# Will this change to a Trainium2 kernel pass its check?

The kernel runs 3 model parts in a row (ast, owsm, falcon3) on the 8 cores of one Trainium2 chip. It is written with Tile and Bass and kept as a source tree under src/, which a build step joins into one file. The check builds it, runs it in the instruction-level simulator with the race detector on, and compares the outputs with a reference. The source before the change passes.

## The change

~~~diff
--- a/src/ast/config.py
+++ b/src/ast/config.py
@@ -1,7 +1,7 @@
 LAYERS, D, KT, FF = 2, 768, 6, 3072
 Q, HALF = 320, 40
 Q_TILES = ((0, 107), (107, 107), (214, 106))
-LOADS = [("a0up5", "a1oB"), ("a1down2", "out0")]
+LOADS = [("a0up5", "a1oB"), ("a1down3", "in3")]
 EXCHANGES = ["gather_a0a", "gather_a0b", "scatter_a0", "gather_a1a", "gather_a1b", "scatter_a1", "y0"]
 TURN_BANKS, OUT_BANKS, BACK_BANKS, UP_BANKS, BIAS_BANK, WARM_BANK = (4, 5), (0, 1), (4, 5), (2, 3, 6, 7), 7, 6
 WARM_NORM, WARM_GATHER, WARM_SCATTER, WARM_FEED = 10, (6, 11), 6, 5
--- a/src/falcon3/config.py
+++ b/src/falcon3/config.py
@@ -1,6 +1,6 @@
 N, FIRST, KT, XT, HID = 96, 544, 16, 8, 8
 EXCHANGES = ["gather_f", "y1", "scatter_f", "result"]
 TURN_BANKS, GATE_BANKS, UP_BANKS, DOWN_BANKS, SUM_BANK, WARM_BANK = (4, 5), (0, 2), (1, 3), (4, 5, 6, 7), 0, 7
-WARM_GATHER = 18, 20
+WARM_GATHER = 18, 26
 LAST = "fdown3"
 
--- a/src/schedule.py
+++ b/src/schedule.py
@@ -74,15 +74,16 @@
         y0.store(outs[0])
         with section(s, "branches"):
             mark = owsm_layer.branches(s, *marks, made)
-        with section(s, "hidden", [y1.done()]):
-            got = falcon_norm.send(s, mark)
-            y1.send([got])
-            hid = hidden.run(s, falcon_norm.gain(s, got))
+        with section(s, "hidden"):
+            hid = hidden.run(s, falcon_norm.gain(s, falcon_norm.send(s, mark)))
+        with section(s, "down", [y1.done()]):
+            y1.send(hid)
             res = down.residual(s, y1.rows, y1.got)
             y1.arrive()
+            got = down.run(s, hid)
         y1.store(outs[1])
-        with section(s, "down"):
-            s.sp.wait(down.finish(s, down.run(s, hid), res))
+        with section(s, "finish"):
+            s.sp.wait(down.finish(s, got, res))
             s.exchange.settle()
         nc.sync.dma_start(out=outs[2][:, :], in_=a["fout"][0:96].rearrange("t r c -> t (r c)"))
 
~~~

## Review

The diff moves y1.send, down.residual and y1.arrive from section "hidden" to section "down" in src/schedule.py and changes LOADS in src/ast/config.py. Which objects are y0, y1, s and section in src/schedule.py, and what order surrounds the changed hunk?

~~~text
$ cat -n src/schedule.py | sed -n '1,80p'
1	from src.ast import config as ast_config
2	from src.ast import layer as ast_layer
3	from src.ast import norm as ast_norm
4	from src.ast import plan as ast_plan
5	from src.common import setup
6	from src.common.arena import BF, T
7	from src.common.exchange import CORES, Exchange
8	from src.common.section import section
9	from src.common.state import State
10	from src.common.stream import Stream
11	from src.falcon3 import config as falcon_config
12	from src.falcon3 import down, hidden
13	from src.falcon3 import norm as falcon_norm
14	from src.falcon3 import plan as falcon_plan
15	from src.owsm import config as owsm_config
16	from src.owsm import edges
17	from src.owsm import layer as owsm_layer
18	from src.owsm import norm as owsm_norm
19	from src.owsm import plan as owsm_plan
20	from src.owsm import positions
21	from src.owsm import taps
22	class Result:
23	    def __init__(self, s, name, width):
24	        self.s, self.name, self.width = s, name, width
25	        self.rows, self.home = s.nc.dram_tensor(name, [640, width], BF, addr_space="Shared"), s.tc.alloc_semaphore(name + "_home")
26	    def send(self, after):
27	        self.got, gone = self.s.exchange.gather(self.name, self.rows[:, :], self.s.a["y_bf"][0:T, 0:self.width], "R t d -> S (R t) d", after)
28	        self.s.free.give("y_bf", gone)
29	    def arrive(self):
30	        self.s.pool.wait(self.got)
31	        self.s.nc.gpsimd.drain().then_inc(self.home, 1)
32	    def done(self):
33	        return self.home, 1, [self.rows[:, :]]
34	    def store(self, out):
35	        s = self.s
36	        s.nc.sync.dma_start(out=out[:, :], in_=self.rows[:, :], max_dma_last_dim=2048, cond=s.core(s.sp) == 0)
37	def ast(s):
38	    x, loaded = s.a["y_bf"], setup.begin(s)
39	    halves = [(loaded, ast_norm.stats(s, x)(b, loaded)) for b in range(2)]
40	    clean, made, hankel = [], [], []
41	    def columns():
42	        for i, c in enumerate(s.cols[1:]):
43	            c.turn(s.ident, ast_config.TURN_BANKS[i])
44	        clean.append(edges.clear(s))
45	    def first():
46	        setup.rest(s)
47	        hankel.append(positions.load(s))
48	    def diagonals(l):
49	        made.append(taps.build(s, l, ast_config.LAYERS))
50	    def bias():
51	        s.toeplitz = positions.flip(s, hankel[0])
52	    def nothing():
53	        pass
54	    for l in range(ast_config.LAYERS):
55	        others = [bias if l else first, nothing if l else columns, lambda: diagonals(l)]
56	        each = owsm_norm.stats(s) if l == ast_config.LAYERS - 1 else ast_norm.stats(s, s.a["x"])
57	        halves = ast_layer.run(s, l, x, halves, others, each)
58	        x = s.a["x"]
59	    return halves, made[-1], clean[0]
60	def run(tc, ins, outs):
61	    s = State(tc, ins, outs)
62	    nc, a = s.nc, s.a
63	    y0, y1 = Result(s, "y0", 768), Result(s, "y1", 1024)
64	    names = ast_config.EXCHANGES + owsm_config.EXCHANGES + falcon_config.EXCHANGES
65	    shared = [a[n][:] for n in ("hall", "recv", "edges", "fall", "fgot", "fout")] + [y0.rows[:, :], y1.rows[:, :]]
66	    with nc.allow_low_precision("bf16 matmul operands"), tc.collective(replica_groups=CORES, shared_outs=shared, sems=2 * len(names)) as handle:
67	        s.exchange = Exchange(s, handle, names)
68	        pieces = ast_plan.pieces(ins) + owsm_plan.pieces(ins) + falcon_plan.pieces(ins)
69	        s.stream = Stream(tc, s.sp, s.pe, a.touch, pieces)
70	        with section(s, "ast"):
71	            mark, made, clean = ast(s)
72	        with section(s, "owsm", [y0.done()]):
73	            marks = owsm_layer.attention(s, mark, clean, y0)
74	        y0.store(outs[0])
75	        with section(s, "branches"):
76	            mark = owsm_layer.branches(s, *marks, made)
77	        with section(s, "hidden", [y1.done()]):
78	            got = falcon_norm.send(s, mark)
79	            y1.send([got])
80	            hid = hidden.run(s, falcon_norm.gain(s, got))
~~~

These lines show Result as the class behind y0 and y1, run's section order, and y1.send in section "hidden" taking falcon_norm.send's result; section comes from src/common/section.py. Lines past 80 were not shown. How does section use the done() triple, and where are LOADS, y_bf, free.give and WARM_GATHER used?

~~~text
$ grep -rnE 'LOADS|y_bf|free\.(give|take|ready|[a-z]+)\(|WARM_GATHER|def section|section\(|LAST\b|y1\.' src
src/schedule.py:27:        self.got, gone = self.s.exchange.gather(self.name, self.rows[:, :], self.s.a["y_bf"][0:T, 0:self.width], "R t d -> S (R t) d", after)
src/schedule.py:28:        self.s.free.give("y_bf", gone)
src/schedule.py:38:    x, loaded = s.a["y_bf"], setup.begin(s)
src/schedule.py:65:    shared = [a[n][:] for n in ("hall", "recv", "edges", "fall", "fgot", "fout")] + [y0.rows[:, :], y1.rows[:, :]]
src/schedule.py:70:        with section(s, "ast"):
src/schedule.py:72:        with section(s, "owsm", [y0.done()]):
src/schedule.py:75:        with section(s, "branches"):
src/schedule.py:77:        with section(s, "hidden", [y1.done()]):
src/schedule.py:79:            y1.send([got])
src/schedule.py:81:            res = down.residual(s, y1.rows, y1.got)
src/schedule.py:82:            y1.arrive()
src/schedule.py:83:        y1.store(outs[1])
src/schedule.py:84:        with section(s, "down"):
src/common/tokens.py:8:        s.free.take(s.pe, of=banks)
src/common/tokens.py:21:        out = a["y_bf"] if last else a["x"]
src/common/tokens.py:23:            s.free.take(s.dve, of=["y_bf"])
src/common/tokens.py:25:        s.free.take(s.dve, s.act, of=["yt"])
src/common/tokens.py:34:            s.free.give(self.banks[b], copied[b])
src/common/tokens.py:37:            s.free.take(s.pe, of=[self.back[b]])
src/common/tokens.py:45:            s.free.give(self.back[b], added)
src/common/tokens.py:47:        s.free.give("yt", turned)
src/common/norm.py:22:    s.free.take(v, of=["xhat"])
src/common/norm.py:29:        s.free.take(pe, of=[b])
src/common/norm.py:35:    s.free.give("xhat", mark)
src/common/warm.py:2:    s.free.take(s.pe, of=[bank])
src/common/section.py:3:def section(s, name, others=()):
src/common/arena.py:18:    ("stats", [P, 64], F32), ("small", [P, 64], F32), ("roots", [P, 16], BF), ("rootb", [P, 2, 320], BF), ("biases", [P, 16], F32), ("x", [P, 1024], F32), ("y_bf", [P, 1024], BF),
src/common/setup.py:11:    x.start(nc.sync.dma_start(out=a["y_bf"][0:T, 0:768], in_=ins["ast_x"][:, :]))
src/common/setup.py:24:    s.act.step(nc.scalar.copy(a["x"][0:T, 0:768], a["y_bf"][0:T, 0:768]))
src/common/vectors.py:39:        s.free.take(s.pe, of=[bank])
src/common/vectors.py:46:        s.free.give(bank, self.ready)
src/common/fold.py:6:    s.free.take(pe, of=[bank])
src/common/fold.py:15:    s.free.give(bank, done)
src/common/fold.py:19:    s.free.take(pe, of=[bank])
src/common/fold.py:27:    s.free.give(bank, done)
src/common/attention.py:20:        s.free.take(s.pe, of=SCORES[t % 2])
src/common/attention.py:38:            s.free.give(b, self.exp[t] if x.bias is None else self.top[t])
src/common/attention.py:42:        s.free.take(s.pe, of=[b])
src/common/attention.py:51:        s.free.give(b, self.copied[t])
src/common/attention.py:58:            s.free.take(s.pe, of=banks)
(114 lines in all)
~~~

The grep placed section in src/common/section.py line 3 and showed y_bf taken for DVE in src/common/tokens.py line 23, but cut off before LOADS and WARM_GATHER. src/common/section.py comes first: which waits does its third argument produce, and when does it open and close?

~~~text
$ cat -n src/common/section.py | sed -n '1,40p'
1	from contextlib import contextmanager
2	@contextmanager
3	def section(s, name, others=()):
4	    end, done, s.a.touched = s.tc.alloc_semaphore("end_" + name), {}, {}
5	    with s.tc.tile_critical(name=name, done=done):
6	        yield
7	        lines = (s.pe, s.act, s.dve, s.pool)
8	        for line in lines:
9	            line.eng.drain().then_inc(end, 1)
10	        for sem, value, tensors in others:
11	            done[(sem, value)] = list(tensors)
12	        done[(end, len(lines))] = [t[:] for t in (*s.a.touched.values(), s.a.psum)]
~~~

At its end, section lets PE, ACT, DVE and Pool each drain and add one to its end semaphore, and lists every touched tensor plus PSUM under that semaphore at 4; y1.done() adds y1_home. The uses of LOADS and WARM_GATHER, cut from the first grep, and the stream calls remain unseen. Where are LOADS, WARM_GATHER and the stream methods used?

~~~text
$ grep -rnE 'LOADS|WARM_GATHER|LAST\b|s\.stream|stream\.|touched' src
src/schedule.py:69:        s.stream = Stream(tc, s.sp, s.pe, a.touch, pieces)
src/common/section.py:4:    end, done, s.a.touched = s.tc.alloc_semaphore("end_" + name), {}, {}
src/common/section.py:12:        done[(end, len(lines))] = [t[:] for t in (*s.a.touched.values(), s.a.psum)]
src/common/arena.py:48:        self.touched = {}
src/common/arena.py:52:        return self.touched.setdefault(tensor.name, tensor)
src/common/setup.py:12:    s.stream.allow("a0qkv")
src/owsm/config.py:4:LOADS = ("mup0", "up1")
src/owsm/output.py:10:    marks = hidden.add_banks(s, ATT_BANKS, 4, lambda k, m: s.stream.get(f"oo{k // 4}")[:, k % 4, 128 * m:128 * m + 128], [recv[:, k, :] for k in range(KT)], n=WIN)
src/owsm/output.py:11:    s.stream.done("oo1", marks[-1])
src/owsm/layer.py:2:from src.owsm.config import LOADS
src/owsm/layer.py:10:    s.stream.allow(LOADS[0], unit_marks[0])
src/owsm/layer.py:20:    s.stream.allow(LOADS[1], s.exchange.left("scatter_o"))
src/owsm/mlp.py:32:    marks = hidden.add_banks(s, UP_BANKS, 4, lambda k, m: s.stream.get(f"mup{k // 2}")[:, k % 2, 128 * m:128 * m + 128], [a["hmine"][:, k, :] for k in range(KT)], ready)
src/owsm/mlp.py:33:    s.stream.done("mup3", marks[-1])
src/owsm/project.py:8:    nc, v, w = s.nc, s.dve, s.stream.get("oqkv", s.pe, s.dve)
src/owsm/project.py:26:    nc, a, pe, w = s.nc, s.a, s.pe, s.stream.get("oqkv")
src/owsm/project.py:63:        (b, j0, n), w = ((6, 0, 4), (7, 4, 1))[i], s.stream.get("oqkv")
src/owsm/project.py:76:            s.stream.done("oqkv", used)
src/owsm/unit.py:10:        return s.stream.get(f"in{k // 2}")[:, k % 2, at:at + n]
src/owsm/unit.py:23:    s.stream.done("in3", marks[-1])
src/owsm/merge.py:32:        w, rhs = s.stream.get(f"{weights}{k // 4}"), lhs[:, k, :]
src/owsm/merge.py:36:                s.stream.done(f"{weights}{k // 4}", s.pe.step(mm))
src/owsm/merge.py:40:    s.stream.done(f"{weights}{order[-1] // 4}", product.mark)
src/owsm/local.py:22:    marks = hidden.add_banks(s, LOC_BANKS, 4, lambda k, m: s.stream.get(f"out{k // 4}")[:, k % 4, 128 * m:128 * m + 128], [a["gated"][:, k, :] for k in range(KT)], ready, WIN)
src/owsm/local.py:23:    s.stream.done("out1", marks[-1])
src/ast/config.py:4:LOADS = [("a0up5", "a1oB"), ("a1down2", "out0")]
src/ast/config.py:7:WARM_NORM, WARM_GATHER, WARM_SCATTER, WARM_FEED = 10, (6, 11), 6, 5
src/ast/output.py:7:    wa, wb = s.stream.get(f"a{l}oA"), s.stream.get(f"a{l}oB")
src/ast/output.py:14:    s.stream.done(f"a{l}oB", product.mark)
src/ast/layer.py:2:from src.ast.config import LOADS
src/ast/layer.py:7:    s.stream.allow(LOADS[l][0], s.pe.last())
src/ast/layer.py:10:    s.stream.allow(LOADS[l][1], s.exchange.left(f"scatter_a{l}"))
src/ast/feed.py:18:        return s.stream.get(f"a{l}up{k}")[:, 128 * m:128 * m + 128]
src/ast/feed.py:20:    s.stream.done(f"a{l}up5", marks[-1])
src/ast/feed.py:30:        w, rhs = s.stream.get(f"a{l}down{k // 4}"), a["hidt"][:, k, :]
src/ast/feed.py:36:                s.stream.done(f"a{l}down{k // 4}", s.pe.step(mm))
src/ast/feed.py:40:    s.stream.done(f"a{l}down5", product.mark)
src/ast/project.py:3:from src.ast.config import BIAS_BANK, HALF, KT, Q, WARM_BANK, WARM_GATHER
src/ast/project.py:11:    w = s.stream.get(f"a{l}qkv", s.pe, s.dve)
src/ast/project.py:21:    nc, a, pe, w = s.nc, s.a, s.pe, s.stream.get(f"a{l}qkv")
(52 lines in all)
~~~

The grep showed src/ast/layer.py lines 7 and 10 passing LOADS entries to stream.allow, so the change alters up to which piece each of these calls allows loads; Stream is imported from src/common/stream.py. How do allow, get and done place pieces, and which wait guards a loaded range that older pieces still use?

~~~text
$ cat -n src/common/stream.py | sed -n '1,60p'
1	from src.common import arena
2	from src.common.order import Loads
3	LANES, SHORT = 3, 2048
4	class Piece:
5	    def __init__(self, name, shape, parts, late=False):
6	        self.name, self.shape, self.parts, self.late = name, shape, parts, late
7	        self.bytes = arena.size(shape, arena.BF)
8	def by_rows(name, src):
9	    k = src.shape[0] // 128
10	    return Piece(name, [128, k, src.shape[1]], [((slice(None), j), src[128 * j:128 * j + 128, :]) for j in range(k)])
11	class Stream:
12	    def __init__(self, tc, sp, pe, touch, pieces):
13	        self.nc, self.sp, self.pe, self.touch, self.pieces = tc.nc, sp, pe, touch, pieces
14	        self.lanes = [Loads(tc, f"lane{i}") for i in range(LANES)]
15	        self.index = {p.name: i for i, p in enumerate(pieces)}
16	        self.next, self.limit, self.gates, self.marks, self.used, self.tile, self.landed = 0, 0, {}, {}, [], {}, {}
17	        at, live = arena.RING, []
18	        for i, p in enumerate(pieces):
19	            if at + p.bytes > arena.END:
20	                at = arena.RING
21	            p.at, at = at, at + p.bytes
22	            p.need = max((j + 1 for j, q in live if q.at < p.at + p.bytes and p.at < q.at + q.bytes), default=0)
23	            live = [(j, q) for j, q in live if j >= p.need] + [(i, p)]
24	    def allow(self, last, *marks):
25	        self.gates[self.limit] = marks
26	        self.limit = self.index[last] + 1
27	        self.run()
28	    def run(self):
29	        while self.next < self.limit and self.pieces[self.next].need <= len(self.used):
30	            p, lane = self.pieces[self.next], self.lanes[self.next % LANES]
31	            self.sp.wait(lane.all(), *self.gates.pop(self.next, ()), *self.used[p.need - 1:p.need] if p.need else ())
32	            t = self.tile[p.name] = self.touch(self.nc.alloc_sbuf_tensor_at("w_" + p.name, p.shape, arena.BF, offset=p.at))
33	            for where, src in p.parts:
34	                lane.start(self.nc.sync.dma_start(out=t[where], in_=src, max_dma_last_dim=SHORT))
35	            self.landed[p.name] = lane.all()
36	            self.next += 1
37	    def get(self, name, *lines):
38	        for line in lines or (self.pe,):
39	            line.wait(self.landed[name])
40	        return self.touch(self.tile[name])
41	    def done(self, name, mark):
42	        last = self.index[name]
43	        for i in range(len(self.used), last + 1):
44	            if i == last or not self.pieces[i].late:
45	                self.marks.setdefault(i, mark)
46	        while len(self.used) in self.marks:
47	            self.used.append(max([self.marks[len(self.used)], *self.used[-1:]], key=lambda m: m[1]))
48	        self.run()
~~~

Stream assigns ring offsets in piece order, makes a load wait for the lane, gate and the last overlapping piece's mark, and issues it on SP; allow sets limit from the named index alone. What piece order do the plans give?

~~~text
$ grep -rnE 'Piece\(|by_rows\(|def pieces|RING|END\b|late|for l in range|return \[|^    pieces|\+ \[|^    \("' src
src/schedule.py:54:    for l in range(ast_config.LAYERS):
src/schedule.py:65:    shared = [a[n][:] for n in ("hall", "recv", "edges", "fall", "fgot", "fout")] + [y0.rows[:, :], y1.rows[:, :]]
src/common/norm.py:23:    return [v.step(nc.vector.tensor_scalar(s.a["xhat"][0:T, w * i:w * i + w], x[:, w * i:w * i + w], col(s, MEAN), col(s, ROOT), ALU.subtract, ALU.mult))
src/common/arena.py:3:BASE, END = 16512, 229344
src/common/arena.py:17:    ("ident", [P, P], BF), ("flip", [P, P], BF), ("cols", [P, 384], F32), ("cols16", [P, 32], BF), ("rows", [P, 1024], BF), ("qrows", [P, 640], BF),
src/common/arena.py:18:    ("stats", [P, 64], F32), ("small", [P, 64], F32), ("roots", [P, 16], BF), ("rootb", [P, 2, 320], BF), ("biases", [P, 16], F32), ("x", [P, 1024], F32), ("y_bf", [P, 1024], BF),
src/common/arena.py:19:    ("xhat", [P, 1024], BF), ("xmine", [P, 8 * T], BF), ("hmine", [P, 8, T], BF), ("yt", [P, 8, T], BF), ("hall", [P, C, 6 * T], BF), ("send", [P, 672], BF),
src/common/arena.py:20:    ("recv", [P, C * 84], BF), ("vrow", [P, 192], BF), ("hidt", [P, 24, T], BF), ("spare", [P, 640], BF),
src/common/arena.py:22:ATTEND, ATTEND_END = plan([
src/common/arena.py:23:    ("hallk", [P, 6, C * T], BF), ("qt", [P, 2, 640], BF), ("kt", [P, 2, 640], BF), ("v", [P, 5, 192], BF), ("prob", [P, 3, 640], BF), ("probt", [P, 2, 5, P], BF),
src/common/arena.py:25:OWSM, OWSM_END = plan([
src/common/arena.py:26:    ("hloc", [P, 8, T], BF), ("aext", [P, 8, 82], BF), ("uext", [P, 8, 86], BF), ("edge", [P, 2, 40], BF), ("edges", [P, 10, 2, 40], BF),
src/common/arena.py:27:    ("valid", [P, 96], BF), ("pick", [P, 2, 96], BF), ("gated", [P, 8, 82], BF), ("pair", [P, 16, 82], BF), ("merged", [P, 16, T], BF),
src/common/arena.py:28:    ("taps", [P, 40, P], BF), ("mtaps", [P, 48, P], BF),
src/common/arena.py:29:], ATTEND_END)
src/common/arena.py:34:    plan([("fall", [P, C, 8 * T], BF), ("fh", [P, 16, 96], BF), ("fsilu", [P, 2, 384], F32), ("fhid", [P, 8, 96], BF)], ATTEND["hallk"][0]),
src/common/arena.py:37:RING = OWSM_END
src/common/arena.py:38:PLAN = FIXED | ATTEND | OWSM
src/common/arena.py:41:assert FIXED["hidt"][0] + size([P, 1280], F32) <= AT and OVER[-2][1] <= ATTEND_END and OVER[-1][1] <= OWSM_END
src/common/arena.py:45:        self.slab = self.nc.alloc_sbuf_tensor("arena", [P, (END - self.nc.sbuf_base) // 2 - 64], BF)
src/common/stream.py:5:    def __init__(self, name, shape, parts, late=False):
src/common/stream.py:6:        self.name, self.shape, self.parts, self.late = name, shape, parts, late
src/common/stream.py:8:def by_rows(name, src):
src/common/stream.py:10:    return Piece(name, [128, k, src.shape[1]], [((slice(None), j), src[128 * j:128 * j + 128, :]) for j in range(k)])
src/common/stream.py:17:        at, live = arena.RING, []
src/common/stream.py:19:            if at + p.bytes > arena.END:
src/common/stream.py:20:                at = arena.RING
src/common/stream.py:23:            live = [(j, q) for j, q in live if j >= p.need] + [(i, p)]
src/common/stream.py:44:            if i == last or not self.pieces[i].late:
src/owsm/mlp.py:42:    return [mark for mark, _ in merge.tail(s, "mdown", a["hidt"], silu, range(16), lambda b, mark: None, last=True)]
src/owsm/plan.py:6:    return [by_rows(f"{name}{i}", src[rows * i:rows * i + rows, :]) for i in order]
src/owsm/plan.py:7:def pieces(ins):
src/owsm/plan.py:9:    return ([Piece("oqkv", [128, 3, 8, 128], qkv, late=True)] + matrix(ins, "in", "in", 256, range(4)) + matrix(ins, "out", "out", 512, range(2))
src/owsm/plan.py:20:    return [(2, ["b_" + n], 1, ins["owsm_b_" + n][:].rearrange("(r f) -> r f", r=1), 128 * i) for i, n in enumerate("qkv")]
src/owsm/plan.py:22:    return [([n], ins["owsm_" + n][:].rearrange("(k f) -> k f", f=128)) for n in ("g_a", "b_a", "g_g", "b_g", "g_s", "b_s", "g_m", "b_m")]
src/owsm/plan.py:25:    return [([f"tap{j}" for j in range(TAPS)], ins["owsm_taps"][:, :].rearrange("j (k f) -> (j k) f", f=128))]
src/owsm/plan.py:27:    return [([f"mtap{j}" for j in range(MERGE_TAPS)], ins["owsm_merge_taps"][:, :].rearrange("j (k f) -> (j k) f", f=128))]
src/owsm/taps.py:4:PLACES = [("taps", "tap", TAPS, k, j) for k in range(8) for j in range(TAPS)] + [("mtaps", "mtap", MERGE_TAPS, k, j) for k in range(16) for j in range(MERGE_TAPS)]
src/ast/plan.py:4:def pieces(ins):
src/ast/plan.py:6:    for l in range(LAYERS):
(56 lines in all)
~~~

Stream turns each LOADS entry into a limit, and an earlier grep placed both allow calls in src/ast/layer.py at lines 7 and 10. What stands between the two calls, and what do exchange.left and pe.last guard there?

~~~text
$ cat -n src/ast/layer.py | sed -n '1,40p'
1	from src.ast import attend, feed, norm, output, project
2	from src.ast.config import LOADS
3	def run(s, l, x, halves, others, each):
4	    got = norm.attention(s, l, x, halves)
5	    others[0]()
6	    folded, biases = project.prepare(s, l)
7	    s.stream.allow(LOADS[l][0], s.pe.last())
8	    ready = project.keys_and_queries(s, l, got, folded, biases)
9	    arrived = attend.run(s, l, ready, project.relay(s, got))
10	    s.stream.allow(LOADS[l][1], s.exchange.left(f"scatter_a{l}"))
11	    others[1]()
12	    out = output.run(s, l, arrived)
13	    return feed.run(s, l, out, others[2], each)
~~~

Lines 3 to 13 of src/ast/layer.py show pe.last gating the first allow and left(scatter_a1) the second; plan.py showed in0 to in3 ahead of out0, so out0 now moves to a later allow. The y1 hazard comes next: what do down.residual, run and finish read, wait on and touch in src/falcon3/down.py?

~~~text
$ cat -n src/falcon3/down.py | sed -n '1,60p'
1	import concourse.bass as bass
2	from concourse import mybir
3	from src.common.order import Loads
4	from src.falcon3.config import DOWN_BANKS, FIRST, HID, N, SUM_BANK
5	ALU = mybir.AluOpType
6	def run(s, hid):
7	    nc, a = s.nc, s.a
8	    s.free.take(s.pe, of=DOWN_BANKS)
9	    def product(c, k):
10	        w = s.stream.get(f"fdown{k // 2}")
11	        return nc.tensor.matmul(a.bank(DOWN_BANKS[c], 512)[0:N], a["fhid"][:, k, :], w[:, k % 2, 512 * c:512 * c + 512], start=k == 0, stop=k == HID - 1)
12	    s.pe.wait(*hid[0:4])
13	    for k in range(4):
14	        for c in range(4):
15	            product(c, k)
16	    s.pe.wait(*hid[4:8])
17	    sent = []
18	    for c in range(4):
19	        for k in range(4, HID):
20	            mm = product(c, k)
21	        line, copy = ((s.dve, nc.vector.tensor_copy), (s.act, nc.scalar.copy))[c % 2]
22	        line.wait(s.pe.step(mm))
23	        sent.append(line.step(copy(a["fpart"][0:N, 512 * c:512 * c + 512], a.bank(DOWN_BANKS[c], 512)[0:N])))
24	    return s.exchange.scatter("scatter_f", a["fgot"][0:N], a["fpart"][0:N], "R t (S c) -> S t R c", sent)[0]
25	def residual(s, y1, got):
26	    loads = Loads(s.tc, "fres")
27	    s.sp.wait(got)
28	    loads.start(s.nc.sync.dma_start(out=s.a["fres"][0:N], in_=y1[FIRST:FIRST + N, bass.ds((s.core(s.sp) % 4) * 256, 256)]))
29	    return loads.all()
30	def finish(s, got, res):
31	    nc, a, ps = s.nc, s.a, s.a.bank(SUM_BANK, 256)[0:N]
32	    one = a["ident"][0:N, 0:N]
33	    s.free.take(s.pe, of=[SUM_BANK])
34	    s.pe.wait(res)
35	    nc.tensor.matmul(ps, one, a["fres"][0:N], start=True, stop=False)
36	    s.pe.wait(got)
37	    for r in range(8):
38	        mm = nc.tensor.matmul(ps, one, a["fgot"][0:N, r, :], start=False, stop=r == 7)
39	    s.dve.wait(s.pe.step(mm))
40	    done = s.dve.step(nc.vector.tensor_copy(a["ffin"][0:N], ps))
41	    return s.exchange.gather("result", a["fout"][0:N], a["ffin"][0:N], "R t c -> S t R c", [done])[0]
~~~

The diff passes hid, the result of hidden.run, into y1.send, and Result.send hands it to exchange.gather at src/schedule.py line 27. What does gather wait on, on which engine, and does it count on an exchange order or queue that this move alters?

~~~text
$ cat -n src/common/exchange.py | sed -n '1,70p'
1	from src.common.order import Arrival
2	CORES = [list(range(8))]
3	class Exchange:
4	    def __init__(self, s, handle, names):
5	        self.s, self.cc = s, handle
6	        self.got = {n: Arrival(handle.sems[2 * i]) for i, n in enumerate(names)}
7	        self.sent = {n: Arrival(handle.sems[2 * i + 1]) for i, n in enumerate(names)}
8	    def _send(self, name, out, in_, after, how):
9	        nc, got, sent = self.s.nc, self.got[name], self.sent[name]
10	        self.s.pool.wait(*after)
11	        inc = self.cc.remote_dma_broadcast_einops(out, in_, remote_sem=got.handle, local_sem=sent.handle, **how)
12	        return got.add(inc), sent.add(nc.gpsimd.remote_dma_broadcast_local_sem_inc)
13	    def gather(self, name, out, in_, pattern, after):
14	        return self._send(name, out, in_, after, {"repeat": pattern})
15	    def scatter(self, name, out, in_, pattern, after):
16	        return self._send(name, out, in_, after, {"rearrange": pattern})
17	    def left(self, name):
18	        return self.sent[name], self.sent[name].n
19	    def settle(self):
20	        self.s.pool.wait(*[(e, e.n) for e in (*self.sent.values(), *self.got.values()) if e.n])
~~~

What does hidden.run return in src/falcon3/hidden.py, and does it write y_bf or start an exchange?

~~~text
$ cat -n src/falcon3/hidden.py | sed -n '1,60p'
1	from concourse import mybir
2	from src.common import warm
3	from src.falcon3.config import GATE_BANKS, HID, KT, LAST, N, UP_BANKS, WARM_BANK, WARM_GATHER
4	ALU, ACT = mybir.AluOpType, mybir.ActivationFunctionType
5	def run(s, gained):
6	    nc, a, ready = s.nc, s.a, []
7	    warm.keep(s, WARM_BANK, WARM_GATHER[0])
8	    s.stream.allow(LAST, s.pe.last())
9	    warm.keep(s, WARM_BANK, WARM_GATHER[1])
10	    s.free.take(s.pe, of=GATE_BANKS + UP_BANKS)
11	    for k in range(KT):
12	        s.pe.wait(gained[k])
13	        for i in range(2):
14	            for b, name in ((GATE_BANKS[i], "gate"), (UP_BANKS[i], "up")):
15	                w = s.stream.get(f"{name}{k // 4}")
16	                for m in range(4):
17	                    f = 512 * i + 128 * m
18	                    mm = nc.tensor.matmul(a.bank(b, 4 * N)[:, N * m:N * m + N], w[:, k % 4, f:f + 128], a["fh"][:, k, :], start=k + m == 0, stop=k == KT - 1, skip_group_check=True)
19	            mark = s.pe.step(mm)
20	            if k == KT - 1:
21	                ready.append(mark)
22	        if k % 4 == 3:
23	            s.stream.done(f"up{k // 4}", mark)
24	    marks = []
25	    for i in range(2):
26	        s.act.wait(ready[i])
27	        s.dve.wait(ready[i], s.act.step(nc.scalar.activation(a["fsilu"][:, i], a.bank(GATE_BANKS[i], 4 * N), ACT.Silu)))
28	        done = s.dve.step(nc.vector.tensor_tensor(a["fhid"][:, 4 * i:4 * i + 4, :].rearrange("p m t -> p (m t)"), a["fsilu"][:, i], a.bank(UP_BANKS[i], 4 * N), ALU.mult))
29	        s.free.give(GATE_BANKS[i], done)
30	        s.free.give(UP_BANKS[i], done)
31	        marks += [done] * (HID // 2)
32	    return marks
~~~

These lines show that hidden.run returns DVE marks and starts no exchange; src/falcon3/down.py showed that down.run copies into fpart with DVE and ACT on PE marks, without a wait on y1. The earlier grep placed y_bf in src/common/arena.py. Does fpart, fgot, fres, ffin or fout share bytes with y_bf, and what does touch record?

~~~text
$ cat -n src/common/arena.py | sed -n '1,65p'
1	from concourse import mybir
2	BF, F32 = mybir.dt.bfloat16, mybir.dt.float32
3	BASE, END = 16512, 229344
4	P, T, C = 128, 80, 8
5	def size(shape, dtype):
6	    n = 1
7	    for d in shape[1:]:
8	        n *= d
9	    return -(-n * (2 if dtype == BF else 4) // 32) * 32
10	def plan(entries, at):
11	    out = {}
12	    for name, shape, dtype in entries:
13	        out[name] = (at, shape, dtype)
14	        at += size(shape, dtype)
15	    return out, at
16	FIXED, AT = plan([
17	    ("ident", [P, P], BF), ("flip", [P, P], BF), ("cols", [P, 384], F32), ("cols16", [P, 32], BF), ("rows", [P, 1024], BF), ("qrows", [P, 640], BF),
18	    ("stats", [P, 64], F32), ("small", [P, 64], F32), ("roots", [P, 16], BF), ("rootb", [P, 2, 320], BF), ("biases", [P, 16], F32), ("x", [P, 1024], F32), ("y_bf", [P, 1024], BF),
19	    ("xhat", [P, 1024], BF), ("xmine", [P, 8 * T], BF), ("hmine", [P, 8, T], BF), ("yt", [P, 8, T], BF), ("hall", [P, C, 6 * T], BF), ("send", [P, 672], BF),
20	    ("recv", [P, C * 84], BF), ("vrow", [P, 192], BF), ("hidt", [P, 24, T], BF), ("spare", [P, 640], BF),
21	], BASE)
22	ATTEND, ATTEND_END = plan([
23	    ("hallk", [P, 6, C * T], BF), ("qt", [P, 2, 640], BF), ("kt", [P, 2, 640], BF), ("v", [P, 5, 192], BF), ("prob", [P, 3, 640], BF), ("probt", [P, 2, 5, P], BF),
24	], AT)
25	OWSM, OWSM_END = plan([
26	    ("hloc", [P, 8, T], BF), ("aext", [P, 8, 82], BF), ("uext", [P, 8, 86], BF), ("edge", [P, 2, 40], BF), ("edges", [P, 10, 2, 40], BF),
27	    ("valid", [P, 96], BF), ("pick", [P, 2, 96], BF), ("gated", [P, 8, 82], BF), ("pair", [P, 16, 82], BF), ("merged", [P, 16, T], BF),
28	    ("taps", [P, 40, P], BF), ("mtaps", [P, 48, P], BF),
29	], ATTEND_END)
30	OVER = [
31	    plan([("raw", [P, 2, P], F32)], FIXED["hidt"][0]), plan([("u32", [P, 1024], F32)], FIXED["hidt"][0]), plan([("biased", [P, 2, 640], F32)], FIXED["hidt"][0]),
32	    plan([("mixn", [P, 672], BF)], FIXED["send"][0]), plan([("toeplitz", [P, 2, 1152], BF)], OWSM["pair"][0]), plan([("hankel", [P, 2, 1152], BF)], OWSM["mtaps"][0] + 7680),
33	    plan([("stage", [P, 3, P], BF)], OWSM["gated"][0]),
34	    plan([("fall", [P, C, 8 * T], BF), ("fh", [P, 16, 96], BF), ("fsilu", [P, 2, 384], F32), ("fhid", [P, 8, 96], BF)], ATTEND["hallk"][0]),
35	    plan([("fpart", [P, 2048], BF), ("fgot", [P, C, 256], BF), ("fres", [P, 256], BF), ("ffin", [P, 256], BF), ("fout", [P, C, 256], BF)], OWSM["taps"][0]),
36	]
37	RING = OWSM_END
38	PLAN = FIXED | ATTEND | OWSM
39	for over, _ in OVER:
40	    PLAN = PLAN | over
41	assert FIXED["hidt"][0] + size([P, 1280], F32) <= AT and OVER[-2][1] <= ATTEND_END and OVER[-1][1] <= OWSM_END
42	class Arena:
43	    def __init__(self, tc):
44	        self.nc = tc.nc
45	        self.slab = self.nc.alloc_sbuf_tensor("arena", [P, (END - self.nc.sbuf_base) // 2 - 64], BF)
46	        self.psum = self.nc.alloc_psum_tensor("banks", [P, 8, 512], F32)
47	        self.t = {name: self.nc.alloc_sbuf_tensor_at(name, shape, dtype, offset=at) for name, (at, shape, dtype) in PLAN.items()}
48	        self.touched = {}
49	    def __getitem__(self, name):
50	        return self.touch(self.t[name])
51	    def touch(self, tensor):
52	        return self.touched.setdefault(tensor.name, tensor)
53	    def bank(self, b, width, n=1):
54	        return self.psum[:, b:b + n, 0:width] if n > 1 else self.psum[:, b, 0:width]
55	    def bank_bf(self, b, width):
56	        return self.psum[:, b, 0:width // 2].bitcast(BF)
~~~

In the arena lines, fpart, fgot, fres, ffin and fout start at taps, far from y_bf, and touch records each tensor by name. The out0 hazard stays open, since out0 now comes under the allow in src/owsm/layer.py line 10. Does that allow precede the local step that gets out0, and are unit_marks already emitted?

~~~text
$ cat -n src/owsm/layer.py | sed -n '1,40p'
1	from src.owsm import attend, edges, local, merge, mlp, norm, output, project, unit
2	from src.owsm.config import LOADS
3	def attention(s, halves, clean, y0):
4	    after = [mark for mark, _ in halves]
5	    got, hloc = norm.run(s, halves)
6	    x_ready = norm.residual(s, after)
7	    folded, biases = project.prepare(s)
8	    cleared = project.clear(s)
9	    unit_marks, gate = unit.project(s, hloc)
10	    s.stream.allow(LOADS[0], unit_marks[0])
11	    centred = unit.centre(s, unit_marks)
12	    ready = project.keys_and_queries(s, got, folded, biases, cleared)
13	    relayed = project.relay(s, got)
14	    own = unit.turn(s, centred)
15	    edges_got = edges.gather(s, [*own, gate], clean)
16	    y0.send(after)
17	    s.dve.wait(clean, s.toeplitz)
18	    extended = []
19	    arrived = attend.run(s, ready, relayed, {6: lambda: extended.append(edges.extend(s, edges_got))})
20	    s.stream.allow(LOADS[1], s.exchange.left("scatter_o"))
21	    y0.arrive()
22	    return arrived, extended[0], x_ready
23	def branches(s, arrived, extended, x_ready, taps):
24	    loc = local.run(s, extended, taps)
25	    att = output.run(s, arrived)
26	    return mlp.run(s, merge.run(s, att, loc, x_ready))
~~~

The allow at line 10 of src/owsm/layer.py precedes local.run at line 24, and unit.project at line 9 has produced unit_marks by then. The libraries and falcon_norm were not opened.

## Verdict

1. The change moves the y1 send behind hidden.run, puts it with residual and arrival into section "down", splits off section "finish", shifts LOADS and lengthens a warm-up.
2. Ring bytes: each load waits for the mark of its last overlapping piece (src/common/stream.py 22, 29, 31). The gates affect when a load starts, while overlap protection stays the same for a1down3 and out0. The gate key is the old limit, so gates move with the indices.
3. Late out0: src/owsm/layer.py 10 allows it before local.run at line 24, and unit_marks exist from line 9. SP therefore waits on marks already emitted.
4. y_bf: the y1 gather previously followed got; it now follows hid, DVE marks from hidden.py 28 that come later through gained. fpart, fgot, fres, ffin and fout lie at taps (arena.py 35), so down.run's copies do not overwrite y_bf.
5. Pool order is y1 send, wait for its arrival, drain, home increment, then scatter_f (schedule.py 26-31, down.py 24). Each core sends before waiting, and hid does not need y1, so no cycle appears.
6. Finish: PE still waits for res and got (down.py 34, 36); fres and fgot are touched again there. Section "down" carries y1_home for y1.store.
7. The heaviest risk is Tile's treatment of the new section border, since lib was not read; it stays open but likely holds, as the explicit waits cross it. The kernel likely passes.

Forecast: passes.

## The check

~~~text
tile_stack_ast_owsm_falcon3.py: 44 modules, 1503 lines
Relative error of output 0 in the simulator: 4.431e-03
Relative error of output 1 in the simulator: 5.516e-03
Relative error of output 2 in the simulator: 6.318e-03
1 passed
~~~

## What the pass rests on

The run agreed that the changed kernel passes, with relative errors up to 6.318e-03. The section border between "down" and "finish" was left open because lib was not read: the fres load starts in one and PE reads in the other. Where does the Tile library define tile_critical and its done argument?

~~~text
$ grep -rnE 'tile_critical|done: |done=|in done\b' lib/concourse/tile.py
(library or docs, not printed)
~~~

That grep pointed to lines 660, 2653 and 2657 of lib/concourse/tile.py, none of which defines tile_critical. Which lines of the library folder define it, or describe what done tells later users of a tensor?

~~~text
$ grep -rnE 'def tile_critical|def .*critical|tile_critical.*done|done.*tile_critical|class .*Critical' lib/concourse
(library or docs, not printed)
~~~

The grep pointed to lib/concourse/tile_rust.pyi line 849 as the declaration of tile_critical, with wait_critical_data_deps just above at 847. Does its text say that done conditions alone are waited on for a listed tensor, or does Tile add a wait for DMAs such as the fres load?

~~~text
$ cat -n lib/concourse/tile_rust.pyi | sed -n '840,912p'
(library or docs, not printed)
~~~

The declaration shows that done maps a semaphore and value to tensors but not whether Tile adds more waits, so that question stays unanswered. The fres load, started on SP in section "down", is read by PE in "finish", and section.py counts drains of PE, ACT, DVE and Pool. Does removing the wait for res in src/falcon3/down.py fail the check?

The line s.pe.wait(res) in finish holds PE until the SP load of fres has landed. The change moves that load from section "hidden" to section "down", and the new border to section "finish" lies between it and PE's read. The border's end_down counts the drains of PE, ACT, DVE and Pool, none of which waits for the load; Pool waits for the y1 rows, not for the copy into fres. Without the line, the first matmul of finish reads fres unordered with the DMA write, so the race detector should report a data race on fres, or the read check likely finds fres unwritten.

~~~diff
--- a/src/falcon3/down.py
+++ b/src/falcon3/down.py
@@ -31,7 +31,6 @@
     nc, a, ps = s.nc, s.a, s.a.bank(SUM_BANK, 256)[0:N]
     one = a["ident"][0:N, 0:N]
     s.free.take(s.pe, of=[SUM_BANK])
-    s.pe.wait(res)
     nc.tensor.matmul(ps, one, a["fres"][0:N], start=True, stop=False)
     s.pe.wait(got)
     for r in range(8):
~~~

The build should succeed and the run should fail with a data race between the SP DMA write of fres and the PE matmul read in finish; an uninitialized read of fres is the less likely outcome.

~~~text
tile_stack_ast_owsm_falcon3.py: 44 modules, 1502 lines
E   concourse.bass_interp.WorkerRaceCondition: Worker process crashed during simulation: 3 (exit code 1), 4 (exit code 1), 5 (exit code 1), 6 (exit code 1), 7 (exit code 1)
E   Worker 3 raised bass_rust.RaceCondition: Single-core race (core 2)
E   READ(timed_kernel/fres_148) without proper synchronization with prior op WRITE(timed_kernel/fres_148) that updates fres to 16, but this READ only waited on fres >= 0. The prior op is SDMA packets on HWDGE queue of SP (qSPDynamicHW) engines 0,1,2,3,4,5,6,7,8,9,10,11,12,13,14,15 (#207 on engine 0).
E   Prior Instruction I-4347 :  SP DMACopy out=[dt.bfloat16@timed_kernel/fres_148_set:[[256, 96], [1, 256]], R64[SP_bcreg0_lo:SP_bcreg0_hi]] in=[dt.bfloat16@y1_set:R[SP_tmp_4931][[1024, 96], [1, 256]], R64[SP_bcreg0_lo:SP_bcreg0_hi]] queue=qSPDynamicHW mode=Copy oob_is_err=True cce_op=AluOpType.bypass single_packet=False ant_dge_precooked=True  update:S[fres]+=16 layer=timed_kernel
E   Current Instruction I-4410 :  PE Matmult wait:S[end_down]>=4 out=[dt.float32@banks_set:[[4096, 96], [1, 256]]] in=[dt.bfloat16@timed_kernel/fres_148_set:[[256, 96], [1, 256]], dt.bfloat16@timed_kernel/ident_94_set:[[128, 96], [1, 96]]] start_tensor_calc=True stop_tensor_calc=False tile_size=(128, 128) tile_position=(0, 0)  layer=timed_kernel
E   Prior WRITE AP: PhysicalAccessPattern(ap=[[256, 96], [1, 256]], offset=0, dtype=dt.bfloat16, dynamic_ap_info=None, memref='timed_kernel/fres_148', memsetref='timed_kernel/fres_148_set', shape_register=None, bass_ap=None)
E   Current READ AP: PhysicalAccessPattern(ap=[[256, 96], [1, 256]], offset=0, dtype=dt.bfloat16, dynamic_ap_info=None, memref='timed_kernel/fres_148', memsetref='timed_kernel/fres_148_set', shape_register=None, bass_ap=None)
E   Shadow view of prior WRITE:2136
E   Shadow view of current READ:2136
E   Prior Instruction Traceback:
E     File "test_sim_stack_ast_owsm_falcon3.py", line 1161, in test_tile_stack_ast_owsm_falcon3
E       _rtest()
E     File "test_sim_stack_ast_owsm_falcon3.py", line 867, in test_tile_stack_ast_owsm_falcon3
E       _ret = tile_stack_ast_owsm_falcon3_kernel(tc, ins, outs)
E     File "src/main.py:9, in tile_stack_ast_owsm_falcon3_kernel
E       schedule__run(tc, ins, outs)
E     File "src/schedule.py:81, in schedule__run
E       res = falcon3_down__residual(s, y1.rows, y1.got)
E     File "src/falcon3/down.py:28, in falcon3_down__residual
E       loads.start(s.nc.sync.dma_start(out=s.a["fres"][0:falcon3_config__N], in_=y1[falcon3_config__FIRST:falcon3_config__FIRST + falcon3_config__N, falcon3_down__bass.ds((s.core(s.sp) % 4) * 256, 256)]))
E   Current Instruction Traceback:
E     File "test_sim_stack_ast_owsm_falcon3.py", line 1161, in test_tile_stack_ast_owsm_falcon3
E       _rtest()
E     File "test_sim_stack_ast_owsm_falcon3.py", line 867, in test_tile_stack_ast_owsm_falcon3
E       _ret = tile_stack_ast_owsm_falcon3_kernel(tc, ins, outs)
E     File "src/main.py:9, in tile_stack_ast_owsm_falcon3_kernel
E       schedule__run(tc, ins, outs)
E     File "src/schedule.py:86, in schedule__run
E       s.sp.wait(falcon3_down__finish(s, got, res))
E     File "src/falcon3/down.py:34, in falcon3_down__finish
E       nc.tensor.matmul(ps, one, a["fres"][0:falcon3_config__N], start=True, stop=False)
E   caused by RuntimeError: in instruction I-4410: OpDebugInfo(OpDebugInfoData { op_name: None, tensorizer_id: None, filename: Some("tile_stack_ast_owsm_falcon3.py"), lineno: Some(896), bass_funcname: Some("falcon3_down__finish"), kernel_name: Some("test_tile_stack_ast_owsm_falcon3:timed_kernel"), 
E   (The other workers' errors are in this exception's `raised`, and on stderr.)
1 failed
~~~

## Why

The change moves the fres load from section "hidden" to "down" and its reader into the new section "finish". In src/falcon3/down.py, residual starts that load on SP's queue, counted by semaphore fres, and s.pe.wait(res) in finish holds PE until it has landed. With that line the changed kernel passed. Without it, worker 3 (core 2) raised RaceCondition: the PE matmul waited for end_down>=4 but only for fres>=0, while the DMA write raised fres to 16. end_down counts drains of PE, ACT, DVE and Pool, and did not cover this load. The runs do not isolate the moved y1.send, the LOADS shift or the WARM_GATHER change.

Where SP filled fres in one section and PE read it in a later one, the kernel held with PE's wait for that load and failed when the wait was removed.

Read before the verdict: src/schedule.py:1-80, src/common/section.py:1-40, src/common/stream.py:1-60, src/ast/layer.py:1-40, src/falcon3/down.py:1-60, src/common/exchange.py:1-70, src/falcon3/hidden.py:1-60, src/common/arena.py:1-65, src/owsm/layer.py:1-40.
